# Will this change to a Trainium2 kernel pass its check?

The kernel runs 3 model parts in a row (bertl, olmo1, exaone) on the 8 cores of one Trainium2 chip. It is written with Tile and Bass and kept as a source tree under src/, which a build step joins into one file. The check builds it, runs it in the instruction-level simulator with the race detector on, and compares the outputs with a reference. The source before the change passes.

## The change

~~~diff
--- a/src/bertl/load.py
+++ b/src/bertl/load.py
@@ -14,6 +14,8 @@
         if j == TILES - 1:
             for n in "qkv":
                 cx.stream.load(f"b_w{n}", rows(ins[f"w_{n}"], KD), short=False)
+            columns_of(cx, cx.nc.sync, "qvec")
+    columns_of(cx, cx.nc.sync, "fvec")
 def o_weights(cx):
     ins = inputs(cx)
     blocks = ins["w_o"].rearrange("(r p) n -> r p n", p=P)
--- a/src/olmo1/plan.py
+++ b/src/olmo1/plan.py
@@ -9,10 +9,10 @@
 ROWS = 3 * OWN
 def buffers():
     out = [
-        bf("o_wlo", (KHALF, QKV), "start", "u1"),
-        bf("o_whi", (KHALF, QKV), "start", "u1"),
+        bf("o_wlo", (KHALF, QKV), "u0", "d1"),
+        bf("o_whi", (KHALF, QKV), "u0", "d1"),
         bf("o_wqkv", (KHALF, QKV), "u0", "qb"),
-        *ring(bf, "o_fold", 4, (QKV,), "u0", "u1"),
+        *ring(bf, "o_fold", 4, (QKV,), "u0", "d1"),
         *ring(bf, "o_wo", HEADS, (D,), "a1", "ab"),
         *[bf(f"o_wdown.{k}", (D,), ("qb", "ab")[k > 5], "db") for k in range(KF)],
         bf("o_vec16", (NVEC,), "start", "u0"),
--- a/src/schedule.py
+++ b/src/schedule.py
@@ -40,8 +40,7 @@
         drams = [d[:, :, :] for d in [*cx.y0, cx.y1]]
         stack.enter_context(exchange.opened(cx, inbox.SIZES, drams, SETS))
         stack.enter_context(tc.manual_schedule(engines=IN_ORDER))
-        first_layer(cx)
-        second_layer(cx)
+        second_layer(cx, first_layer(cx))
         both_last(cx)
 def loads(cx):
     yield from o_load.tables(cx)
@@ -61,13 +60,16 @@
         lead(cx.loads, s) if isinstance(s, int) else lead(s, 1)
 def first_layer(cx):
     scalar, vector = cx.nc.scalar.copy, cx.nc.vector.tensor_copy
-    for n in ("qvec", "fvec"):
-        b_load.columns_of(cx, cx.nc.scalar, n)
     act.want(cx, act.EXP)
     warm(cx, 7)
     consts.build(cx)
     cx.loads = loads(cx)
     b_load.first(cx)
+    b_load.o_weights(cx)
+    b_load.up_weights(cx)
+    o_load.vectors(cx, cx.nc.sync)
+    e_load.vectors(cx, cx.nc.sync)
+    b_load.down_weights(cx)
     cx.core = cx.nc.gpsimd.partition_id()
     b_load.residuals(cx, 0)
     b_load.residuals(cx, 1)
@@ -78,15 +80,8 @@
     lead(qkv0, 3)
     b_load.vectors(cx, "qvec", vector)
     drain(qkv0)
-    b_load.o_weights(cx)
-    b_load.up_weights(cx)
-    o_load.qkv_weights(cx, "lo")
-    o_load.vectors(cx, cx.nc.sync)
-    e_load.vectors(cx, cx.nc.sync)
     cx.enter("q1")
     weave(b_attention.run(cx, 0), b_qkv.run(cx, 1))
-    cx.stream.hold(cx.live["b_mix", 0])
-    b_load.down_weights(cx)
     cx.enter("a1")
     drain(b_attention.run(cx, 1))
     b_load.vectors(cx, "fvec", scalar)
@@ -97,6 +92,7 @@
     drain(project1, norm0)
     lead(norm1, 1)
     cx.stream.hold(cx.live["b_x1", 0])
+    o_load.qkv_weights(cx, "lo")
     o_load.qkv_weights(cx, "hi")
     warm(cx, 4, "sc")
     drain(norm1)
@@ -112,20 +108,19 @@
     down0 = b_ffn.down(cx, 0, ("dve", "act"))
     cx.stream.hold(cx.live["b_x1", 1])
     lead(cx.loads, 6)
-    drain(b_oproj.residual(cx, 1))
-    run_order(cx, [down0, fold, fold, down0, fold, fold, down0, fold])
-    drain(down0)
+    drain(b_oproj.residual(cx, 1), down0)
     cx.enter("u1")
     up1 = b_ffn.up(cx, 1)
-    run_order(cx, [up1, fold, up1, fold, up1, fold, up1])
-    drain(up1, fold)
+    run_order(cx, [up1, up1, up1, fold, up1, fold, fold])
     act.want(cx, act.EXP)
-def second_layer(cx):
+    return fold
+def second_layer(cx, fold):
     f0, n0 = b_finish.run(cx, 0), o_entry.norm(cx, 0)
     cx.enter("d1")
     d1 = b_ffn.down(cx, 1, ("act", "act"))
     cx.stream.hold(cx.live["b_sums", 0])
     run_order(cx, [f0, 4, d1, f0, d1, d1, n0])
+    drain(fold)
     warm(cx, 3, "sc")
     drain(d1, n0, o_load.turn_tables(cx))
     warm(cx, 3, "sc")
~~~

## Review

The diff moves weight loads of the first layer and the fold of the second layer's weights, and changes lifetimes in src/olmo1/plan.py. Starting at the hunk itself: in which order do src/schedule.py's functions load, and what does run_order do?

~~~text
$ cat -n src/schedule.py | sed -n '1,80p'
1	from contextlib import ExitStack
2	from src.bertl import attention as b_attention
3	from src.bertl import ffn as b_ffn
4	from src.bertl import finish as b_finish
5	from src.bertl import load as b_load
6	from src.bertl import oproj as b_oproj
7	from src.bertl import plan as b_plan
8	from src.bertl import qkv as b_qkv
9	from src.common import act, consts, exchange, inbox
10	from src.common.context import Ctx
11	from src.common.dims import BF16, CORES, ENG
12	from src.common.matmul import warm
13	from src.common.order import drain, lead, some, weave
14	from src.exaone import attention as e_attention
15	from src.exaone import ffn as e_ffn
16	from src.exaone import keys as e_keys
17	from src.exaone import load as e_load
18	from src.exaone import oproj as e_oproj
19	from src.exaone import plan as e_plan
20	from src.exaone import qkv as e_qkv
21	from src.olmo1 import attention as o_attention
22	from src.olmo1 import entry as o_entry
23	from src.olmo1 import ffn as o_ffn
24	from src.olmo1 import finish as o_finish
25	from src.olmo1 import load as o_load
26	from src.olmo1 import norm as o_norm
27	from src.olmo1 import plan as o_plan
28	from src.olmo1.config import SLICES
29	STAGES = ["start", "q0", "q1", "a1", "u0", "d0", "u1", "d1", "qa", "qb", "ab", "ga", "da", "dk", "gb0", "gb1", "gb2", "gb3", "db", "tail"]
30	RINGS = {"mm": [0, 1, 2], "up": [0, 1, 2, 5], "ln": [3, 5], "pv": [5], "sc": [3, 4], "tp": [6, 7], "l3": [5, 6, 7], "sums": [3, 4, 6, 7]}
31	SETS = 36
32	IN_ORDER = {ENG.PE, ENG.Activation, ENG.DVE, ENG.Pool, ENG.SP}
33	def plan():
34	    return inbox.plan("start", "tail") + consts.plan("start", "tail") + b_plan.buffers() + o_plan.buffers() + e_plan.buffers()
35	def run(tc, ins, outs):
36	    with ExitStack() as stack:
37	        cx = Ctx(tc, ins, outs, stack, plan(), STAGES, RINGS)
38	        cx.y0 = [tc.nc.dram_tensor(f"y0_{s}", [CORES, 48, 1024], BF16) for s in range(2)]
39	        cx.y1 = tc.nc.dram_tensor("y1_0", [CORES, 16, 2048], BF16)
40	        drams = [d[:, :, :] for d in [*cx.y0, cx.y1]]
41	        stack.enter_context(exchange.opened(cx, inbox.SIZES, drams, SETS))
42	        stack.enter_context(tc.manual_schedule(engines=IN_ORDER))
43	        first_layer(cx)
44	        second_layer(cx)
45	        both_last(cx)
46	def loads(cx):
47	    yield from o_load.tables(cx)
48	    yield from o_load.o_weights(cx)
49	    for s in range(SLICES):
50	        yield from o_load.gate_weights(cx, s)
51	    yield from o_load.down_weights(cx)
52	    yield from e_load.past(cx, "k")
53	    yield from e_load.qkv_weights(cx)
54	    yield from e_load.past(cx, "v")
55	    yield from e_load.o_weights(cx)
56	    for n in ("gate", "up"):
57	        yield from e_load.gate_weights(cx, n)
58	    yield from e_load.down_weights(cx)
59	def run_order(cx, stages):
60	    for s in stages:
61	        lead(cx.loads, s) if isinstance(s, int) else lead(s, 1)
62	def first_layer(cx):
63	    scalar, vector = cx.nc.scalar.copy, cx.nc.vector.tensor_copy
64	    for n in ("qvec", "fvec"):
65	        b_load.columns_of(cx, cx.nc.scalar, n)
66	    act.want(cx, act.EXP)
67	    warm(cx, 7)
68	    consts.build(cx)
69	    cx.loads = loads(cx)
70	    b_load.first(cx)
71	    cx.core = cx.nc.gpsimd.partition_id()
72	    b_load.residuals(cx, 0)
73	    b_load.residuals(cx, 1)
74	    consts.build_mine(cx)
75	    o_load.constants(cx)
76	    cx.enter("q0")
77	    qkv0 = b_qkv.run(cx, 0)
78	    lead(qkv0, 3)
79	    b_load.vectors(cx, "qvec", vector)
80	    drain(qkv0)
~~~

The diff's later hunks change src/schedule.py from line 81 on. The question for these lines: where do the fold, up1, the phases u0, u1 and d1, and the holds on the stream stand in the old order?

~~~text
$ cat -n src/schedule.py | sed -n '81,160p'
81	    b_load.o_weights(cx)
82	    b_load.up_weights(cx)
83	    o_load.qkv_weights(cx, "lo")
84	    o_load.vectors(cx, cx.nc.sync)
85	    e_load.vectors(cx, cx.nc.sync)
86	    cx.enter("q1")
87	    weave(b_attention.run(cx, 0), b_qkv.run(cx, 1))
88	    cx.stream.hold(cx.live["b_mix", 0])
89	    b_load.down_weights(cx)
90	    cx.enter("a1")
91	    drain(b_attention.run(cx, 1))
92	    b_load.vectors(cx, "fvec", scalar)
93	    drain(b_oproj.project(cx, 0))
94	    norm0, project1, norm1 = b_oproj.finish(cx, 0), b_oproj.project(cx, 1), b_oproj.finish(cx, 1)
95	    lead(norm0, 1)
96	    cx.enter("u0")
97	    drain(project1, norm0)
98	    lead(norm1, 1)
99	    cx.stream.hold(cx.live["b_x1", 0])
100	    o_load.qkv_weights(cx, "hi")
101	    warm(cx, 4, "sc")
102	    drain(norm1)
103	    e_load.tables(cx)
104	    e_load.constants(cx)
105	    fold = o_load.fold_qkv_weights(cx)
106	    scalar(cx.new("o_vec")[:], cx.t["o_vec16"][:])
107	    drain(b_oproj.residual(cx, 0))
108	    warm(cx, 4, "sc")
109	    up0 = b_ffn.up(cx, 0)
110	    drain(up0)
111	    cx.enter("d0")
112	    down0 = b_ffn.down(cx, 0, ("dve", "act"))
113	    cx.stream.hold(cx.live["b_x1", 1])
114	    lead(cx.loads, 6)
115	    drain(b_oproj.residual(cx, 1))
116	    run_order(cx, [down0, fold, fold, down0, fold, fold, down0, fold])
117	    drain(down0)
118	    cx.enter("u1")
119	    up1 = b_ffn.up(cx, 1)
120	    run_order(cx, [up1, fold, up1, fold, up1, fold, up1])
121	    drain(up1, fold)
122	    act.want(cx, act.EXP)
123	def second_layer(cx):
124	    f0, n0 = b_finish.run(cx, 0), o_entry.norm(cx, 0)
125	    cx.enter("d1")
126	    d1 = b_ffn.down(cx, 1, ("act", "act"))
127	    cx.stream.hold(cx.live["b_sums", 0])
128	    run_order(cx, [f0, 4, d1, f0, d1, d1, n0])
129	    warm(cx, 3, "sc")
130	    drain(d1, n0, o_load.turn_tables(cx))
131	    warm(cx, 3, "sc")
132	    cx.stream.hold(cx.live["o_n", 0])
133	    lead(cx.loads, 2)
134	    cx.enter("qa")
135	    qkv0 = o_entry.qkv(cx, 0)
136	    f1, n1 = b_finish.run(cx, 1), o_entry.norm(cx, 1)
137	    run_order(cx, [f1, f1, *[qkv0] * 6, n1, *[qkv0] * 6])
138	    warm(cx, 3, "pv")
139	    lead(n1, 1)
140	    drain(n1, qkv0)
141	    cx.enter("qb")
142	    a0 = o_attention.run(cx, (0,))
143	    drain(a0)
144	    cx.stream.hold(cx.live["o_n", 1])
145	    lead(cx.loads, 2)
146	    qkv1, norm0 = o_entry.qkv(cx, 1), o_norm.run(cx, 0)
147	    run_order(cx, [qkv1, 1, qkv1, 1, qkv1, qkv1, 1, qkv1, 1, qkv1, norm0, 1, norm0, qkv1, 1, qkv1, qkv1, 1, qkv1, qkv1, 1])
148	    drain(qkv1, norm0)
149	    lead(cx.loads, 2)
150	    cx.enter("ab")
151	    a123, g0 = o_attention.run(cx, (1, 2, 3)), o_ffn.gate(cx, 0, ["ab", "ga", "ga", "ga"])
152	    run_order(cx, [a123, a123, 1] * 3 + [a123, g0, a123, a123, g0, a123])
153	    drain(a123)
154	    run_order(cx, [g0, g0])
155	    cx.enter("ga")
156	    run_order(cx, [g0, 1] * 4 + [g0, g0, 1, g0, g0, 1])
157	    drain(g0)
158	def both_last(cx):
159	    n1, keys, down0 = o_norm.run(cx, 1), e_keys.turn(cx), o_ffn.down(cx, 0)
160	    act.want(cx, act.EXP)
~~~

The diff adds columns_of calls to src/bertl/load.py. The question for these lines: which queue and which buffers does each loader use, and does b_load.first already run within a stream?

~~~text
$ cat -n src/bertl/load.py | sed -n '1,75p'
1	from concourse import bass
2	from src.bertl.config import KD, KF, MINE, SEGMENTS, TILES
3	from src.bertl.plan import VEC
4	from src.common.consts import BIAS
5	from src.common.dims import CORES, OWN, P
6	from src.common.stream import columns, rows
7	def inputs(cx):
8	    return {k[6:]: v for k, v in cx.ins.items() if k.startswith("bertl_")}
9	def first(cx):
10	    ins = inputs(cx)
11	    tokens = ins["x"].rearrange("(j p) d -> j p d", p=P)
12	    for j in range(SEGMENTS * TILES):
13	        cx.stream.load(f"b_x.{j}", tokens[j], short=False)
14	        if j == TILES - 1:
15	            for n in "qkv":
16	                cx.stream.load(f"b_w{n}", rows(ins[f"w_{n}"], KD), short=False)
17	def o_weights(cx):
18	    ins = inputs(cx)
19	    blocks = ins["w_o"].rearrange("(r p) n -> r p n", p=P)
20	    cx.stream.load("b_wo", *[((slice(None), r), blocks[r]) for r in range(CORES)])
21	    for n in ("g_a", "b_a", "g_m", "b_m"):
22	        cx.stream.load("b_" + n.replace("_", ""), ins[n].partition_broadcast(MINE))
23	def up_weights(cx):
24	    cx.stream.load("b_wup", rows(inputs(cx)["w_up"], KD))
25	def down_weights(cx):
26	    cx.stream.load("b_wdown", rows(inputs(cx)["w_down"], KF))
27	def columns_of(cx, queue, n):
28	    names = {"qvec": ("b_q", "b_k", "b_v"), "fvec": ("b_up", "g_a", "b_a")}[n]
29	    columns(cx, queue, f"b_{n}16", VEC, {v: inputs(cx)[v] for v in names})
30	def vectors(cx, n, copy):
31	    copy(cx.new(f"b_{n}")[:], cx.t[f"b_{n}16"][:])
32	def residuals(cx, s):
33	    ins = inputs(cx)
34	    by_core = ins["x"].rearrange("(j c i) d -> j c i d", c=CORES, i=OWN)
35	    own, x1, queue = cx.new(f"b_xown.{s}"), cx.new(f"b_x1.{s}"), cx.nc.gpsimd
36	    for tile, n in ((own, "b_o"), (x1, "b_down")):
37	        queue.memset(tile[:], 0.0)
38	        queue.dma_start(out=tile[BIAS : BIAS + 1, :], in_=ins[n].unsqueeze(0))
39	    for j in range(TILES):
40	        src = by_core[s * TILES + j, bass.ds(cx.core, 1), :, :].squeeze(0)
41	        queue.dma_start(out=own[OWN * j : OWN * (j + 1), :], in_=src)
~~~

By the diff, fold is now drained after cx.enter("d1") and n0's lead; in first_layer the hold on b_mix is dropped and loads are reordered; the loader uses cx.stream for weights. Question from the plan calls on line 34: from which stage to which do the b_ tiles lie?

~~~text
$ cat -n src/bertl/plan.py | sed -n '1,70p'
1	from src.bertl.config import D, HALF, HERE, KD, KF, MINE, N, PARTS, SEGMENTS, TILES
2	from src.common import norms
3	from src.common.arena import bf, f32, ring
4	from src.common.dims import CORES, DIE, OWN, P
5	VEC = {"b_q": 0, "b_k": 1, "b_v": 2, "b_up": 0, "g_a": KF, "b_a": KF + KD}
6	def buffers():
7	    out = [
8	        *[bf(f"b_x.{j}", (D,), "start", ("q0", "q1")[j // TILES]) for j in range(SEGMENTS * TILES)],
9	        *[bf(f"b_w{n}", (KD, P), "start", "q1") for n in "qkv"],
10	        bf("b_wo", (CORES, D), "start", "u0"),
11	        bf("b_wup", (KD, KF * P), "start", "u1"),
12	        bf("b_wdown", (KF, D), "start", "d1"),
13	        bf("b_qvec16", (3,), "start", "a1"),
14	        f32("b_qvec", (3,), "start", "a1"),
15	        bf("b_fvec16", (KF + 2 * KD,), "start", "a1"),
16	        f32("b_fvec", (KF + 2 * KD,), "start", "u1"),
17	        *[bf(f"b_{n}", (D,), "start", "u1", MINE) for n in ("ga", "ba")],
18	        *[bf(f"b_{n}", (D,), "start", "qb", MINE) for n in ("gm", "bm")],
19	        *[x for n in ("b_raw", "b_p") for x in ring(bf, n, 3, (N,), "q0", "a1")],
20	        *ring(f32, "b_col", 4, (3,), "q0", "a1"),
21	        *ring(bf, "b_pT", 2, (TILES, N), "q0", "a1"),
22	        *ring(bf, "b_part", 2, (D,), "d0", "qa"),
23	        *ring(bf, "b_last", 2, (HALF,), "d0", "qa"),
24	    ]
25	    for s, (q, a, o, u, d, e) in enumerate((("q0", "q1", "a1", "u0", "d0", "d1"), ("q1", "a1", "u0", "u1", "d1", "qa"))):
26	        out += [
27	            bf(f"b_xown.{s}", (D,), "start", o),
28	            bf(f"b_x1.{s}", (D,), "start", e),
29	            bf(f"b_xT.{s}", (KD, N), q, q),
30	            *[bf(f"b_{n}.{s}", (N,), q, a) for n in ("qT", "kT")],
31	            bf(f"b_v.{s}", (TILES, P), q, a),
32	            bf(f"b_mix.{s}", (CORES, MINE), a, o),
33	            *norms.plan(f"b_n1.{s}", MINE, 2, o, o),
34	            bf(f"b_n.{s}", (D,), o, "u1", MINE),
35	            bf(f"b_hid.{s}", (KF, HERE), u, d),
36	            *norms.plan(f"b_n2.{s}", MINE, 2, e, e),
37	            f32(f"b_z.{s}", (D,), e, e, MINE),
38	            bf(f"b_y0.{s}", (D,), e, "gb0", MINE),
39	        ]
40	    return out
41	def mix_in(cx, s):
42	    return cx.t["in_d"][:, s * CORES * MINE : (s + 1) * CORES * MINE].rearrange("p (r t) -> p r t", r=CORES)
43	def x1_in(cx, s, part):
44	    n = DIE * KD * MINE // PARTS
45	    return cx.t[f"in_s{s}"][:, part * n : (part + 1) * n].rearrange("p (q k t) -> p q k t", q=DIE, k=KD // PARTS)
46	def part_in(cx, s):
47	    at = 2 * s * D
48	    return cx.t["in_b"][:, at : at + D], cx.t["in_b"][: DIE * OWN, at + D : at + 2 * D]
~~~

The diff changes lifetimes of o_wlo, o_whi and o_fold in src/olmo1/plan.py. Question for these lines: which sizes and stages do the other o_ tiles have?

~~~text
$ cat -n src/olmo1/plan.py | sed -n '1,70p'
1	from src.common import norms
2	from src.common.arena import bf, f32, ring
3	from src.common.dims import CORES, OWN, P
4	from src.olmo1.config import D, E, GROUPS, HALF, HEADS, KD, KF, KHALF, QKV, SLICES, T, TILES, own
5	VEC = {"lo": 0, "hi": KHALF, "g_m": 2 * KHALF}
6	NVEC = 2 * KHALF + KD
7	NORMED = ("in_n", "in_s0")
8	NORMED_PARTS = (1, 2)
9	ROWS = 3 * OWN
10	def buffers():
11	    out = [
12	        bf("o_wlo", (KHALF, QKV), "start", "u1"),
13	        bf("o_whi", (KHALF, QKV), "start", "u1"),
14	        bf("o_wqkv", (KHALF, QKV), "u0", "qb"),
15	        *ring(bf, "o_fold", 4, (QKV,), "u0", "u1"),
16	        *ring(bf, "o_wo", HEADS, (D,), "a1", "ab"),
17	        *[bf(f"o_wdown.{k}", (D,), ("qb", "ab")[k > 5], "db") for k in range(KF)],
18	        bf("o_vec16", (NVEC,), "start", "u0"),
19	        f32("o_vec", (NVEC,), "q0", "gb0"),
20	        bf("o_turn16", (2, TILES, E // 2), "a1", "d1"),
21	        *[bf(f"o_{n}", (T,), "d1", "qb") for n in ("cos", "sin")],
22	        bf("o_swap", (P,), "start", "qb"),
23	        bf("o_mask", (P,), "start", "ab"),
24	        *ring(bf, "o_raw", 6, (3 * P,), "qa", "qb"),
25	        *[x for n in ("o_turn", "o_scaled") for x in ring(bf, n, 2, (3 * P,), "qa", "qb")],
26	        bf("o_qT", (HEADS, T), "qa", "ab"),
27	        bf("o_kT", (HEADS, T), "qa", "ab"),
28	        bf("o_v", (TILES, HEADS * P), "qa", "ab"),
29	        *[x for n in ("o_raw_p", "o_p") for x in ring(bf, n, 3, (T,), "qb", "ab")],
30	        *ring(f32, "o_col", 4, (3,), "qb", "ab"),
31	        *ring(bf, "o_pT", 3, (TILES, P), "qb", "ab"),
32	        *ring(bf, "o_mix", 2, (HEADS, P), "qb", "ab"),
33	        *ring(bf, "o_part", 8, (512,), "qb", "ab"),
34	        *ring(bf, "o_sum", 5, (512,), "da", "db"),
35	        bf("o_rows", (3, 512), "gb3", "tail"),
36	        *ring(bf, "o_y1", 3, (512,), "gb1", "tail"),
37	        *ring(bf, "o_act", 3, (3 * P,), "ab", "gb3"),
38	    ]
39	    for s in range(SLICES):
40	        out += [x for n in "gu" for x in ring(bf, f"o_w{n}.{s}", 2, (KHALF, KF * P // SLICES), ("d0", "d0", "d1", "qa")[s], f"gb{s}")]
41	    for g, (q, n, f, d) in enumerate((("d1", "qb", "ga", "da"), ("qa", "ab", "gb0", "db"))):
42	        out += [
43	            *norms.plan(f"o_n1.{g}", ROWS, 2, q, q),
44	            bf(f"o_n.{g}", (HALF,), q, "qa", ROWS),
45	            bf(f"o_nT.{g}", (KHALF, own(g)), q, "qb"),
46	            *norms.plan(f"o_n2.{g}", own(g), 4, n, f),
47	            bf(f"o_m.{g}", (D,), n, "da" if g else f, own(g)),
48	            bf(f"o_x16.{g}", (D,), n, "gb3" if g else "da", own(g)),
49	            bf(f"o_hT.{g}", (KD, own(g)), n, f),
50	            bf(f"o_hid.{g}", (KF, len(GROUPS[g]) * P), f if g else "ab", d),
51	        ]
52	    return out
53	def normed_in(cx, g, part):
54	    n = CORES * KHALF * own(g) // NORMED_PARTS[g]
55	    tile = cx.t[NORMED[g]]
56	    return tile[:, part * n : (part + 1) * n].rearrange("p (r k t) -> p r k t", r=CORES, k=KHALF // NORMED_PARTS[g])
57	def normed_block(cx, g, k):
58	    part, k = divmod(k, KHALF // NORMED_PARTS[g])
59	    return normed_in(cx, g, part)[:, :, k, :]
60	def hidden_tiles(cx, g):
61	    return [cx.t[n] for n in (("in_n",), ("in_s0", "in_s1"))[g]]
62	def hidden_in(cx, g, k):
63	    tiles = hidden_tiles(cx, g)
64	    per = KD // len(tiles)
65	    view = tiles[k // per].rearrange("p (r k t) -> p r k t", r=CORES, k=per)
66	    return view[:, :, k % per, :]
67	def y1_in(cx, j):
68	    return cx.t[("in_s0", "in_s1", "in_n")[j - 1]][:, :D]
69	def part_in(cx, j):
70	    return cx.t["in_b"][:, j * D : (j + 1) * D]
~~~

The schedule uses cx.enter, cx.new, cx.live and cx.stream. Question: where in src/common are enter, new, hold, load and the placement of buffers defined?

~~~text
$ grep -rnE '^class |^ *def ' src/common
src/common/act.py:4:def want(cx, name):
src/common/act.py:8:def activation(cx, out, in_, func, **how):
src/common/arena.py:8:class Buf:
src/common/arena.py:17:    def nbytes(self):
src/common/arena.py:22:def pack(bufs, stages):
src/common/arena.py:34:def fit(order, at):
src/common/arena.py:47:class Arena:
src/common/arena.py:48:    def __init__(self, tc, stack, bufs, stages, rings):
src/common/arena.py:57:    def enter(self, stage):
src/common/arena.py:60:    def alive(self, name):
src/common/arena.py:64:    def new(self, name):
src/common/arena.py:67:    def slot(self, name):
src/common/arena.py:72:    def bank(self, role, shape, dtype=F32):
src/common/arena.py:82:def ring(make, name, slots, *rest):
src/common/arena.py:84:def bf(name, free, first, last, parts=P):
src/common/arena.py:86:def f32(name, free, first, last, parts=P):
src/common/home.py:5:def engines(rank):
src/common/home.py:7:def send(cx, *batches):
src/common/pipe.py:2:class Pipe:
src/common/pipe.py:3:    def __init__(self, cx):
src/common/pipe.py:6:    def run(self, name, engine, bank, pairs, evacuate, operands, results, **how):
src/common/pipe.py:8:    def sums(self, name, engine, bank, sums, evacuate, operands, results):
src/common/pipe.py:18:    def copy(self, name, engine, bank, pairs, out, operands, result):
src/common/inbox.py:3:def plan(first, last):
src/common/stream.py:5:def rows(ap, k):
src/common/stream.py:7:class Stream:
src/common/stream.py:8:    def __init__(self, cx):
src/common/stream.py:11:    def hold(self, arrival):
src/common/stream.py:13:    def pace(self, section):
src/common/stream.py:20:    def load(self, name, *parts, short=True):
src/common/stream.py:30:def pieces(cx, name, views, **how):
src/common/stream.py:34:def columns(cx, queue, name, at, vecs):
src/common/order.py:2:def arrived(cx, ins):
src/common/order.py:4:def drain(*stages):
src/common/order.py:8:def weave(*stages):
src/common/order.py:12:def lead(stage, pieces):
src/common/order.py:15:def some(stage, pieces):
src/common/order.py:18:def pipeline(units, *phases):
src/common/consts.py:7:def plan(first, last):
src/common/consts.py:17:def diagonal(g, ap, width, base=0, fill=1.0, step=-1):
(89 lines in all)
~~~

The plan showed src/bertl/plan.py and src/olmo1/plan.py stages; the grep put packing, enter and new into src/common/arena.py. Question: how are bytes packed, and what happens if they do not fit?

~~~text
$ cat -n src/common/arena.py | sed -n '1,80p'
1	from dataclasses import dataclass
2	from src.common.dims import BF16, F32, P
3	SBUF_BYTES = 212480
4	BANK_BYTES = 2048
5	ALIGN = 64
6	POWERS = (0.25, 0.5, 0.75, 1, 1.25, 1.5, 2, 3)
7	@dataclass
8	class Buf:
9	    name: str
10	    free: tuple
11	    dtype: object
12	    first: str
13	    last: str
14	    parts: int = P
15	    offset: int = -1
16	    @property
17	    def nbytes(self):
18	        n = 4 if self.dtype == F32 else 2
19	        for d in self.free:
20	            n *= d
21	        return -(-n // ALIGN) * ALIGN
22	def pack(bufs, stages):
23	    at = {s: i for i, s in enumerate(stages)}
24	    life = lambda b: at[b.last] - at[b.first] + 1
25	    full = [sum(b.nbytes for b in bufs if at[b.first] <= i <= at[b.last]) for i in range(len(stages))]
26	    peak = lambda b: max(full[at[b.first] : at[b.last] + 1])
27	    keys = [lambda b, p=p, q=q: -(b.nbytes**p) * life(b) ** q for p in POWERS for q in (0, *POWERS)]
28	    keys += [lambda b: (-peak(b), -b.nbytes), lambda b: (-peak(b), -life(b), -b.nbytes)]
29	    tries = [fit(sorted(bufs, key=key), at) for key in keys]
30	    top, offsets = min(tries, key=lambda x: x[0])
31	    for b in bufs:
32	        b.offset = offsets[b.name]
33	    return top
34	def fit(order, at):
35	    placed, offsets = [], {}
36	    for b in order:
37	        lo, hi = at[b.first], at[b.last]
38	        assert lo <= hi, b.name
39	        pos = 0
40	        for start, end in sorted((s, e) for s, e, first, last in placed if first <= hi and lo <= last):
41	            if pos + b.nbytes <= start:
42	                break
43	            pos = max(pos, end)
44	        offsets[b.name] = pos
45	        placed.append((pos, pos + b.nbytes, lo, hi))
46	    return max(end for _, end, _, _ in placed), offsets
47	class Arena:
48	    def __init__(self, tc, stack, bufs, stages, rings):
49	        self.plan = {b.name: b for b in bufs}
50	        assert len(self.plan) == len(bufs), "two buffers of one name"
51	        used = pack(bufs, stages)
52	        assert used <= SBUF_BYTES, f"the plan needs {used} bytes a partition"
53	        self.sbuf = stack.enter_context(tc.sbuf_pool(name="arena", bufs=1))
54	        self.psum = stack.enter_context(tc.psum_pool(name="banks", bufs=1))
55	        self.rings, self.turn, self.count = rings, dict.fromkeys(rings, 0), 0
56	        self.stages, self.stage = stages, 0
57	    def enter(self, stage):
58	        assert self.stages.index(stage) >= self.stage, stage
59	        self.stage = self.stages.index(stage)
60	    def alive(self, name):
61	        b = self.plan[name]
62	        assert self.stages.index(b.first) <= self.stage <= self.stages.index(b.last), (name, self.stages[self.stage])
63	        return b
64	    def new(self, name):
65	        b = self.alive(name)
66	        return self.sbuf.tile([b.parts, *b.free], b.dtype, offset=b.offset, name=name)
67	    def slot(self, name):
68	        turn = self.turn.setdefault(name, 0)
69	        self.turn[name] += 1
70	        count = sum(n.rpartition(".")[0] == name for n in self.plan)
71	        return self.new(f"{name}.{turn % count}")
72	    def bank(self, role, shape, dtype=F32):
73	        ring = self.rings[role]
74	        at = ring[self.turn[role] % len(ring)]
75	        self.turn[role] += 1
76	        self.count += 1
77	        size = 4 if dtype == F32 else 2
78	        for d in shape[1:]:
79	            size *= d
80	        assert size <= BANK_BYTES, shape
~~~

The grep put hold, load and columns in src/common/stream.py, used by the moved loads. Question: on which queues do loads go, and what waits do hold and pace put before them?

~~~text
$ cat -n src/common/stream.py | sed -n '1,50p'
1	from concourse import mybir
2	from src.common.dims import P
3	RING = 12
4	SHORT = 512
5	def rows(ap, k):
6	    return ap.rearrange("(p k) n -> p k n", p=P, k=k)
7	class Stream:
8	    def __init__(self, cx):
9	        self.cx, self.turn, self.paced, self.held = cx, 0, None, None
10	        self.sems = [cx.tc.alloc_semaphore(f"load{i}") for i in range(RING)]
11	    def hold(self, arrival):
12	        self.held = arrival
13	    def pace(self, section):
14	        after, self.held = self.held or self.cx.last_pe, None
15	        if after is not None and self.paced is not after:
16	            self.paced = after
17	            info = mybir.DependencyInfo(mybir.DependencyClass.Sync, mybir.DependencyReason.DATA)
18	            ins = after.ins if hasattr(after, "then_inc") else after
19	            self.cx.tc.add_manual_dep(section, ins.name, info, reason="pace")
20	    def load(self, name, *parts, short=True):
21	        t = self.cx.t[name] if name in self.cx.t else self.cx.new(name)
22	        sem = self.sems[self.turn % RING]
23	        self.turn += 1
24	        with self.cx.tc.tile_critical(name="load_" + name.replace(".", "_"), done={(sem, 16 * len(parts)): [t[:]]}) as section:
25	            self.pace(section)
26	            for part in parts:
27	                at, src = part if isinstance(part, tuple) else ((slice(None),), part)
28	                self.cx.nc.sync.dma_start(out=t[at], in_=src, max_dma_last_dim=SHORT if short else None).then_inc(sem, 16)
29	        return t
30	def pieces(cx, name, views, **how):
31	    for i, view in enumerate(views):
32	        cx.stream.load(f"{name}.{i}", *(view if isinstance(view, list) else [view]), **how)
33	        yield
34	def columns(cx, queue, name, at, vecs):
35	    t = cx.new(name)
36	    for n, vec in vecs.items():
37	        k = vec.shape[0] // P
38	        queue.dma_start(out=t[:, at[n] : at[n] + k], in_=vec.rearrange("(p k) -> p k", p=P))
~~~

The diff gives run_order fewer fold steps and no down0 steps, and names up1 four times as before. Question: where do b_ffn.up and b_ffn.down yield, and which banks does each piece hold?

~~~text
$ cat -n src/bertl/ffn.py | sed -n '1,60p'
1	from src.bertl.config import HALF, HERE, KD, KF, OWN, PARTS
2	from src.bertl.plan import VEC, part_in, x1_in
3	from src.common.act import GELU, activation, want
4	from src.common.dims import ACT, DIE, P
5	from src.common.matmul import accumulate
6	def up(cx, s):
7	    t, hid = cx.t, cx.new(f"b_hid.{s}")
8	    w = t["b_wup"].rearrange("p k (m f) -> p k f m", f=KF)
9	    banks = [cx.bank("up", [P, 2, HERE]) for _ in range(KF // 2)]
10	    per = KD // PARTS
11	    for part in range(PARTS):
12	        x1 = x1_in(cx, s, part)
13	        for b, bank in enumerate(banks):
14	            fs = (2 * b, 2 * b + 1)
15	            sums = []
16	            for i, f in enumerate(fs):
17	                how = dict(first=part + i == 0, last=(part, i) == (PARTS - 1, 1))
18	                sums.append((bank[:, i, :], [(w[:, part * per + k, f, :], x1[:, :, k, :]) for k in range(per)], how))
19	            if part < PARTS - 1:
20	                for out, pairs, how in sums:
21	                    accumulate(cx, out, pairs, **how)
22	            else:
23	                want(cx, GELU)
24	                evacuate = lambda bank: [gelu(cx, hid, f, bank) for f in fs][-1]
25	                cx.pipe.sums("up", "act", bank, sums, evacuate, [t["b_wup"], t[f"in_s{s}"]], [hid, t["b_fvec"]])
26	                yield
27	        if part < PARTS - 1:
28	            yield
29	def gelu(cx, hid, f, bank):
30	    bias = cx.t["b_fvec"][:, VEC["b_up"] + f : VEC["b_up"] + f + 1]
31	    by_tile = hid[:, f, :].rearrange("p (j q i) -> p q j i", q=DIE, i=OWN)
32	    return activation(cx, by_tile, bank[:, f % 2, :].rearrange("p (q j i) -> p q j i", q=DIE, i=OWN), ACT.Gelu_apprx_tanh, bias=bias)
33	def down(cx, s, engines):
34	    t, sums = cx.t, cx.ex.set()
35	    hid, w = t[f"b_hid.{s}"], t["b_wdown"]
36	    halves = [slice(n * HALF, (n + 1) * HALF) for n in range(2)]
37	    pair, last = part_in(cx, s)
38	    part = cx.arena.slot("b_part")
39	    for n, at in enumerate(halves):
40	        pairs = [(hid[:, f, :P], w[:, f, at]) for f in range(KF)]
41	        cx.pipe.copy("down", engines[n], cx.bank("mm", [P, HALF]), pairs, part[:, at], [hid, w], part)
42	        yield
43	    third, bank = cx.arena.slot("b_last"), cx.bank("mm", [P, HALF])
44	    below = [slice(n * DIE * OWN, (n + 1) * DIE * OWN) for n in range(2)]
45	    each = [(bank[below[n], :], [(hid[:, f, P:], w[:, f, halves[n]]) for f in range(KF)], {}) for n in range(2)]
46	    copy = {"act": cx.nc.scalar.copy, "dve": cx.nc.vector.tensor_copy}[engines[0]]
47	    cx.pipe.sums("down", engines[0], bank, each, lambda b: copy(third[:], b[:]), [hid, w], [third])
48	    row = lambda q, n=0: slice(n * DIE * OWN + OWN * q, n * DIE * OWN + OWN * (q + 1))
49	    two = lambda q: [(pair[row(q, j), :], part[row(q, j), :]) for j in range(2)]
50	    one = lambda q: [(last[row(q), halves[n]], third[row(q, n), :]) for n in range(2)]
51	    cx.ex.mates((sums, two), (sums, one))
52	    sums.close()
53	    cx.live["b_sums", s] = sums.arrival
54	    yield
~~~

The diff drains fold after d1 begins. Question: how do qkv_weights, vectors and fold_qkv_weights in the o_load module use o_wlo, o_whi, o_fold and o_wqkv, and on which engine?

~~~text
$ cat -n src/olmo1/load.py | sed -n '1,80p'
1	from src.common.consts import diagonal
2	from src.common.dims import ACT, ALU, P
3	from src.common.stream import columns, pieces, rows
4	from src.olmo1.config import E, HALF, HEADS, KD, KF, KHALF, SLICES, TILES
5	from src.olmo1.plan import VEC
6	def constants(cx):
7	    g = cx.nc.gpsimd
8	    swap, mask = cx.new("o_swap"), cx.new("o_mask")
9	    g.memset(swap[:], 0.0)
10	    diagonal(g, swap[:], P, base=-E // 2, fill=-1.0)
11	    diagonal(g, swap[:], P, base=E // 2)
12	    g.memset(mask[:], 0.0)
13	    g.affine_select(out=mask[:], in_=mask[:], compare_op=ALU.is_ge, fill=-1e30, base=0, pattern=[[-1, P]], channel_multiplier=1)
14	def tables(cx):
15	    parts = [((slice(None), i), cx.ins[f"olmo1_{n}"].rearrange("(p j) e -> p j e", j=TILES)) for i, n in enumerate(("cos", "sin"))]
16	    cx.stream.load("o_turn16", *parts)
17	    yield
18	def turn_tables(cx):
19	    nc = cx.nc
20	    for i, n in enumerate(("cos", "sin")):
21	        src, dst = cx.t["o_turn16"], cx.new(f"o_{n}")
22	        bank = cx.bank("tp", [P, TILES, P], dtype=src.dtype)
23	        for j in range(TILES):
24	            for h in (0, E // 2):
25	                nc.tensor.transpose(bank[h : h + E // 2, j, :], src[:, i, j, :], cx.t["ident"][:])
26	        nc.scalar.copy(dst.rearrange("e (p j) -> e j p", j=TILES), bank[:])
27	        yield
28	def vectors(cx, queue):
29	    g_a = cx.ins["olmo1_g_a"]
30	    columns(cx, queue, "o_vec16", VEC, {"lo": g_a[:HALF], "hi": g_a[HALF:], "g_m": cx.ins["olmo1_g_m"]})
31	def qkv_weights(cx, half):
32	    first, parts = {"lo": 0, "hi": HALF}[half], []
33	    for q, n in enumerate("qkv"):
34	        at = (slice(None), slice(None), slice(q * HEADS * E, (q + 1) * HEADS * E))
35	        parts.append((at, rows(cx.ins[f"olmo1_w_{n}"][first : first + HALF, :], KHALF)))
36	    cx.stream.load(f"o_w{half}", *parts)
37	def fold_qkv_weights(cx):
38	    nc, t, out = cx.nc, cx.t, cx.new("o_wqkv")
39	    for k in range(KHALF):
40	        a, b = cx.arena.slot("o_fold"), cx.arena.slot("o_fold")
41	        lo, hi = (t["o_vec"][:, VEC[n] + k : VEC[n] + k + 1] for n in ("lo", "hi"))
42	        nc.scalar.activation(a[:], t["o_whi"][:, k, :], ACT.Copy, scale=hi)
43	        nc.vector.tensor_scalar(b[:], t["o_wlo"][:, k, :], lo, None, ALU.mult)
44	        nc.vector.tensor_tensor(out[:, k, :], a[:], b[:], ALU.add)
45	        yield
46	def o_weights(cx):
47	    yield from by_block(cx, "o_wo", "olmo1_w_o", range(HEADS))
48	def gate_weights(cx, s):
49	    wide = KF * P // SLICES
50	    for n, name in (("g", "olmo1_w_gate"), ("u", "olmo1_w_up")):
51	        src = rows(cx.ins[name][:, s * wide : (s + 1) * wide], KD)
52	        yield from pieces(cx, f"o_w{n}.{s}", [src[:, k : k + KHALF] for k in (0, KHALF)])
53	def down_weights(cx):
54	    yield from by_block(cx, "o_wdown", "olmo1_w_down", range(KF))
55	def by_block(cx, name, weight, blocks):
56	    src = cx.ins[weight].rearrange("(k p) n -> k p n", p=P)
57	    yield from pieces(cx, name, [src[k] for k in blocks])
~~~

src/common/stream.py gives each load sem turn % 12 and, where last_pe or the hold gives a new instruction, a pace behind it. Hazards: (a) load 13 reuses the semaphore of load 1, now unpaced; (b) undrained up1 loses pieces; (c) bytes at d1; (d) e_load.vectors called in stage start; (e) o_wlo's new slot. Which constants and vector lifetimes decide these?

~~~text
$ grep -rnE '^(PARTS|KF|KD|KHALF|HEADS|QKV|D|E|N|T|HERE|MINE|TILES|SEGMENTS|SLICES|P|OWN|CORES|DIE|HALF)(, *[A-Z_0-9]+)* =|"e_[a-z]*vec|last_pe' src
src/olmo1/config.py:2:T, D, F = 512, 2048, 8192
src/olmo1/config.py:3:TILES = T // P
src/olmo1/config.py:5:HEADS = 2
src/olmo1/config.py:6:E = 128
src/olmo1/config.py:9:KD = D // P
src/olmo1/config.py:10:KHALF = KD // 2
src/olmo1/config.py:11:HALF = D // 2
src/olmo1/config.py:12:KF = F // CORES // P
src/olmo1/config.py:13:SLICES = 4
src/olmo1/config.py:14:QKV = 3 * HEADS * E
src/bertl/config.py:2:T, D, F = 768, 1024, 4096
src/bertl/config.py:3:SEGMENTS = 2
src/bertl/config.py:4:N = T // SEGMENTS
src/bertl/config.py:5:TILES = N // P
src/bertl/config.py:6:MINE = TILES * OWN
src/bertl/config.py:7:HERE = DIE * MINE
src/bertl/config.py:8:E = 64
src/bertl/config.py:11:KD = D // P
src/bertl/config.py:12:KF = F // DIE // P
src/bertl/config.py:13:HALF = D // 2
src/bertl/config.py:14:PARTS = 2
src/common/pipe.py:17:        self.cx.last_pe = section
src/common/dims.py:2:P = 128
src/common/dims.py:3:CORES = 8
src/common/dims.py:7:DIE = 4
src/common/dims.py:13:OWN = P // CORES
src/common/stream.py:14:        after, self.held = self.held or self.cx.last_pe, None
src/common/matmul.py:6:        cx.last_pe = ins = cx.nc.tensor.matmul(out, lhsT, rhs, start=first and i == 0, stop=last and i == end)
src/common/matmul.py:19:            cx.last_pe = cx.nc.tensor.matmul(out, lhsT, rhs(n), start=i == 0, stop=i == len(steps) - 1)
src/common/matmul.py:20:            arrived(cx, cx.last_pe)
src/common/context.py:18:        self.stream, self.pipe, self.last_pe = Stream(self), Pipe(self), None
src/exaone/sums.py:21:            cx.last_pe = nc.tensor.matmul(out, lhsT, rhs[:, at], start=k == 0, stop=k == len(pairs) - 1)
src/exaone/sums.py:51:    nc.vector.tensor_tensor(y[:], y[:], t["e_vec"][:, gain : gain + KD].unsqueeze(2).to_broadcast([P, KD, B]), ALU.mult)
src/exaone/config.py:6:KD = D // P
src/exaone/config.py:7:KF = F // CORES // P
src/exaone/config.py:9:HEADS = G + 1
src/exaone/config.py:10:QKV = (G + 2) * E
src/exaone/plan.py:20:        bf("e_vec16", (NVEC,), "start", "u0"),
src/exaone/plan.py:21:        f32("e_vec", (NVEC,), "u0", "tail"),
src/exaone/attention.py:6:HALF = CHUNKS // 2
(42 lines in all)
~~~

The constants gave KF = 4096 // 4 // 128 = 8 and PARTS = 2 in src/bertl/config.py, so up yields 1 + 8 // 2 = 5 times, while the new run_order names up1 four times and its drain is gone. e_vec16 lives from start. Does lead in src/common/order.py advance one piece, and does drain alone exhaust a generator, so that the fifth piece is lost?

~~~text
$ cat -n src/common/order.py | sed -n '1,40p'
1	SENDS = "sends"
2	def arrived(cx, ins):
3	    cx.tc.declare_no_dep(ins.ins, group=SENDS, reason="the arrivals count this core's own copy")
4	def drain(*stages):
5	    for s in stages:
6	        for _ in s:
7	            pass
8	def weave(*stages):
9	    left = list(stages)
10	    while left:
11	        left = [s for s in left if next(s, left) is not left]
12	def lead(stage, pieces):
13	    for _ in range(pieces):
14	        next(stage, None)
15	def some(stage, pieces):
16	    for _ in range(pieces):
17	        yield next(stage, None)
18	def pipeline(units, *phases):
19	    last = max(lag for lag, _ in phases)
20	    for step in range(len(units) + last):
21	        for lag, phase in phases:
22	            if 0 <= step - lag < len(units):
23	                phase(*units[step - lag])
24	        yield
~~~

The lines answered: lead (lines 12 to 14) makes one next per piece, and drain (4 to 7) exhausts a generator. So four steps leave the fifth piece of up1 unemitted, and b_hid.1 lacks blocks 6 and 7, which down reads. The packing total and the load semaphore reuse stay open. Does the check report the unwritten read?

## Verdict

1. The change moves loads to the start, gives o_wlo, o_whi and o_fold other lifetimes, carries fold into second_layer, and replaces run_order plus drain(up1, fold) by a list naming up1 four times.
2. src/bertl/config.py gives KF = 4096 // 4 // 128 = 8 and PARTS = 2. In src/bertl/ffn.py, up yields once after part 0 (line 28) and once per bank in part 1 (line 26): 1 + 8 // 2 = 5 pieces.
3. Before, four steps were followed by drain(up1), which emitted the fifth. Now lead (src/common/order.py:12-14) calls next once per step, four in total, and the hunk keeps no drain of up1. The piece for bank 3, blocks f = 6 and 7, is never emitted, neither matmuls nor gelu.
4. down(1) reads hid[:, f] for all f in range(8) (ffn.py:40 and 45). Blocks 6 and 7 of b_hid.1 are unwritten under that tile. This weighs most and should fire as a bad read.
5. fold is drained in d1, within the new ends of o_wlo, o_whi and o_fold; o_wqkv lives u0 to qb. This is closed.
6. e_vec16 and o_vec16 live from start, so their early allocation is closed.
7. Open: the packed total against 212480 bytes. Also open: the 9 loads in first and the 7 behind them make 16, so with RING = 12 the last four reuse semaphores, without the old pace after qkv0 or the hold on b_mix. Whether Tile orders that reuse was not read. Both weigh less than step 4.

Forecast: bad read.

## The check

~~~text
tile_stack_bertl_olmo1_exaone.py: 41 modules, 1770 lines
E   concourse.bass_interp.WorkerFailure: Worker process crashed during simulation: 6 (exit code 1), 8 (exit code 1)
E   Worker 6 raised RuntimeError: Attempt to read data for sbuf tensor b_hid.1_4107 (id: 124) accessed memory that's uninitialized [len(self.mem_ids) = 376]
E   caused by RuntimeError: in instruction I-4247: OpDebugInfo(OpDebugInfoData { op_name: None, tensorizer_id: None, filename: Some("tile_stack_bertl_olmo1_exaone.py"), lineno: Some(136), bass_funcname: Some("common_matmul__accumulate"), kernel_name: Some("test_tile_stack_bertl_olmo1_exaone:timed_kernel"), 
E   (The other workers' errors are in this exception's `raised`, and on stderr.)
1 failed
~~~

## Finding the cause

The check stopped on the unwritten read: worker 6 read uninitialized bytes of b_hid.1 in an instruction of accumulate. Lines already read hold both sides, the five pieces of up and the four steps given to it. Does emitting the fifth piece before first_layer returns let the kernel pass, with the load semaphores still open? The packed bytes fit, since the run got past the assert in src/common/arena.py.

The message names an uninitialized read of sbuf tensor b_hid.1 in instruction I-4247, issued by accumulate. In src/bertl/ffn.py, up(cx, 1) yields 1 + KF // 2 = 1 + 8 // 2 = 5 times: once at line 28 after part 0, and once for each of four banks at line 26. The changed run_order advances up1 four times, and lead in src/common/order.py calls next once for each. The removed drain(up1, fold) used to emit the fifth piece. Without it the closing matmuls and the gelu of blocks f = 6 and 7 are not emitted, so those blocks of b_hid.1 stay unwritten, while down(cx, 1) reads hid[:, f] for all eight f at lines 40 and 45. The change line that set it off is the removal of that drain.

~~~diff
--- a/src/schedule.py
+++ b/src/schedule.py
@@ -112,6 +112,7 @@
     cx.enter("u1")
     up1 = b_ffn.up(cx, 1)
     run_order(cx, [up1, up1, up1, fold, up1, fold, fold])
+    drain(up1)
     act.want(cx, act.EXP)
     return fold
 def second_layer(cx, fold):
~~~

The fifth piece of up1 writes blocks 6 and 7 of b_hid.1 before down(cx, 1) reads them, so the uninitialized read should go away and the check likely passes. The remaining doubt is the reuse of load semaphores by the early loads, which the stopped run may not have judged.

~~~text
tile_stack_bertl_olmo1_exaone.py: 41 modules, 1771 lines
Relative error of output 0 in the simulator: 4.140e-03
Relative error of output 1 in the simulator: 7.398e-03
Relative error of output 2 in the simulator: 1.047e-02
1 passed
~~~

## Why

In src/bertl/ffn.py, up yields once after part 0 and once for each of four banks, so five times. The changed src/schedule.py named up1 four times in run_order and dropped drain(up1, fold); lead calls next once per step. The piece that writes blocks 6 and 7 of b_hid.1 was therefore not emitted, while down(cx, 1) reads all eight blocks. The check stopped at an uninitialized read of b_hid.1 on worker 6. Adding drain(up1) after that run_order, with the rest of the change kept, made the check pass, which bears the mechanism out. In these runs, four steps of up1 with no drain behind them failed, while four steps followed by a drain of up1 held, before the change and in the passing version.

Read before the verdict: src/schedule.py:1-80, src/schedule.py:81-160, src/bertl/load.py:1-75, src/bertl/plan.py:1-70, src/olmo1/plan.py:1-70, src/common/arena.py:1-80, src/common/stream.py:1-50, src/bertl/ffn.py:1-60, src/olmo1/load.py:1-80, src/common/order.py:1-40.
